# Will this change to a Trainium2 kernel pass its check?

The kernel runs 3 model parts in a row (glmedge, zamba, falcon3) on the 8 cores of one Trainium2 chip. It is written with Tile and Bass and kept as a source tree under src/, which a build step joins into one file. The check builds it, runs it in the instruction-level simulator with the race detector on, and compares the outputs with a reference. The source before the change passes.

## The change

~~~diff
--- a/src/common/vectors.py
+++ b/src/common/vectors.py
@@ -3,29 +3,29 @@
 PLAN = [
     ("rows", "const", 4864, [32, 128], BF16), ("vec", "const", 5120, [128, 32], F32), ("heads", "const", 5248, [128, 3, 8], BF16),
     ("gain", "const", 5312, [128, 16], BF16), ("gainf", "const", 5344, [128, 16], F32), ("wdt", "const", 5408, [128, 16, 8], BF16),
-    ("cosn", "const", 5664, [128, 3, 32], BF16), ("sinn", "const", 5856, [128, 3, 32], BF16), ("xown", "state", 12288, [128, 3, 256], BF16),
+    ("cosn", "const", 5664, [128, 3, 32], BF16), ("sinn", "const", 5856, [128, 3, 32], BF16),
 ]
 GM, ZA, GO, FA, COS, SIN, TAPS = 0, 2, 4, 8, 10, 11, 12
-SMALL = 16 * 12
+SMALL = 16 * 11
 def gain(k):
     k.sp.dma_start(out=k.t.gain[:], in_=k.ins["glmedge_g_a"].rearrange("(p k) -> p k", k=16)).then_inc(k.s.early, 16)
 def angles(k):
     for tile, name in ((k.t.cosn, "cos"), (k.t.sinn, "sin")):
         k.sp.dma_start(out=tile[:], in_=k.ins["glmedge_" + name].rearrange("(p b) i -> p b i", b=3)).then_inc(k.s.angles, 16)
+def taps(k):
+    pid, taps = k.act.partition_id(), k.ins["zamba_taps"]
+    rows = k.t.rows[TAPS:TAPS + 20, :]
+    k.act.dma_start(out=rows[0:16], in_=taps[:, bass.ds(pid * 512, 512)].rearrange("j (b c) -> b j c", b=4)).then_inc(k.s.small, 16)
+    pg = taps[:, 4096:4608].rearrange("j (i c) -> j i c", i=2)[:, :, bass.ds(pid // 2 * 64, 64)]
+    k.act.dma_start(out=rows[16:20].rearrange("j (i c) -> j i c", i=2), in_=pg).then_inc(k.s.small, 16)
 def load(k):
     t, ins = k.t, k.ins
     put = lambda out, source: k.sp.dma_start(out=out, in_=source).then_inc(k.s.small, 16)
-    put(t.xown[:], ins["glmedge_x"].rearrange("(b p) d -> p b d", p=128)[:, :, bass.ds(k.pid * 256, 256)])
     for row, n, name in ((GM, 2, "glmedge_g_m"), (ZA, 2, "zamba_g_a"), (GO, 4, "zamba_g_o"), (FA, 2, "falcon3_g_a")):
         put(t.rows[row:row + n, :], ins[name].rearrange("(m p) -> m p", p=128))
     yield
     put(t.rows[COS:COS + 1, :], ins["falcon3_cos"][:, :])
     put(t.rows[SIN:SIN + 1, :], ins["falcon3_sin"][:, :])
-    taps, pair = ins["zamba_taps"], k.pid // 2
-    put(t.rows[TAPS:TAPS + 16, :], taps[:, bass.ds(k.pid * 512, 512)].rearrange("j (b c) -> b j c", b=4))
-    pg = taps[:, 4096:4608].rearrange("j (i c) -> j i c", i=2)[:, :, bass.ds(pair * 64, 64)]
-    put(t.rows[TAPS + 16:TAPS + 20, :].rearrange("j (i c) -> j i c", i=2), pg)
-    yield
     for i, name in enumerate(("dt_bias", "a_log", "skip")):
         put(t.heads[:, i, :], ins["zamba_" + name][:].unsqueeze(0).to_broadcast([128, 8]))
     yield
--- a/src/glmedge/order.py
+++ b/src/glmedge/order.py
@@ -28,15 +28,18 @@
     attend(k, 0)
     qkv.project(k, 2, qkv.V)
     qkv.rotate(k, 1)
+    prep.turn_own(k)
     attention.transpose(k, 0)
     qkv.project(k, 2, qkv.Q0)
     attention.mix(k, 0)
     prep.own(k)
-    attend(k, 1)
+    attention.scores(k, 1)
     qkv.project(k, 2, qkv.Q1)
+    attention.exponents(k, 1)
     qkv.values(k, 2)
+    attention.divide(k, 1)
+    qkv.rotate(k, 2)
     attention.transpose(k, 1)
-    qkv.rotate(k, 2)
     attention.mix(k, 1)
     attend(k, 2)
     oproj.project(k, 0)
--- a/src/glmedge/prep.py
+++ b/src/glmedge/prep.py
@@ -1,3 +1,4 @@
+import concourse.bass as bass
 from src.common import consts, norm, vectors
 from src.common.types import AF, BF16, OP
 from src.glmedge import config
@@ -52,12 +53,13 @@
     last.then_inc(s.tab_pe, 1)
     k.act.wait_ge(s.tab_pe, 1)
     k.act.copy(t.tables[:].rearrange("p i (q b) -> p i b q", b=3), half[:, 0:768].rearrange("p (i b q) -> p i b q", i=2, b=3)).then_inc(s.tab_act, 1)
+def turn_own(k):
+    t, half = k.t, k.bank[5][:].bitcast(BF16)
+    for m in range(2):
+        for b in range(3):
+            k.pe.transpose(half[:, m * 384 + b * 128:m * 384 + (b + 1) * 128], t.x[:, b, bass.ds(k.own * 256 + m * 128, 128)], t.ident[:])
 def own(k):
     t, s, half = k.t, k.s, k.bank[5][:].bitcast(BF16)
-    k.pe.wait_ge(s.small, vectors.SMALL)
-    for m in range(2):
-        for b in range(3):
-            k.pe.transpose(half[:, m * 384 + b * 128:m * 384 + (b + 1) * 128], t.xown[:, b, m * 128:(m + 1) * 128], t.ident[:])
     vectors.turn(k, half[:, 768:800])
     k.act.wait_ge(s.vec_pe, 1)
     k.act.copy(t.vec[:], half[:, 768:800]).then_inc(s.own_act, 1)
--- a/src/schedule.py
+++ b/src/schedule.py
@@ -19,13 +19,16 @@
     prep.fetch(k, 1)
     stream.emit(k, [kv])
     prep.fetch(k, 2)
-    k.pid = k.sp.partition_id()
     stream.emit(k, [q])
     vectors.angles(k)
     small = vectors.load(k)
-    for load in (o, gate, up):
+    for load in (o, gate):
         stream.emit(k, [load])
         next(small)
+    stream.emit(k, [up])
+    vectors.taps(k)
+    k.own = k.pe.partition_id()
+    k.pid = k.sp.partition_id()
     for layer_loads in (zloads.pair, loads.late, vectors.steps, zloads.early, floads.keys, zloads.last, floads.loads, floads.last):
         stream.emit(k, layer_loads(k))
     k.act.preload_act_table_set(norm.TABLE)
~~~

## Review

Nothing has been printed yet beyond the change itself, which drops the tile xown, moves the taps loads to the act queue and lowers SMALL by 16. This look asks what order src/schedule.py gives to the loads, to the layers and to the engines, and what stands ahead of the moved taps loads on the act engine.

~~~text
$ cat -n src/schedule.py | sed -n '1,80p'
1	from src.common import consts, exchange, norm, outputs, stream, vectors
2	from src.common.kernel import Kernel
3	from src.glmedge import down, loads, prep
4	from src.glmedge import order as glmedge
5	from src.falcon3 import attend, final, keys, tokens
6	from src.falcon3 import loads as floads
7	from src.falcon3 import oproj as foproj
8	from src.falcon3 import qkv as fqkv
9	from src.zamba import conv, dt, gate, link, project, scan
10	from src.zamba import loads as zloads
11	from src.zamba import oproj as zoproj
12	from src.zamba import prep as zprep
13	FRONT, REAR = (0, 1), (2, 3)
14	def start(k):
15	    kv, q = loads.first(k)
16	    o, gate, up = loads.early(k)
17	    prep.fetch(k, 0)
18	    vectors.gain(k)
19	    prep.fetch(k, 1)
20	    stream.emit(k, [kv])
21	    prep.fetch(k, 2)
22	    k.pid = k.sp.partition_id()
23	    stream.emit(k, [q])
24	    vectors.angles(k)
25	    small = vectors.load(k)
26	    for load in (o, gate, up):
27	        stream.emit(k, [load])
28	        next(small)
29	    for layer_loads in (zloads.pair, loads.late, vectors.steps, zloads.early, floads.keys, zloads.last, floads.loads, floads.last):
30	        stream.emit(k, layer_loads(k))
31	    k.act.preload_act_table_set(norm.TABLE)
32	    exchange.enter(k)
33	    consts.emit(k)
34	    prep.gain(k)
35	def zamba_front(k):
36	    project.statistics(k, 0)
37	    project.project(k, 0, 0)
38	    down.hand_over(k, 1)
39	    project.project(k, 0, 1)
40	    dt.project(k, 0)
41	    project.spread(k, 0)
42	    project.scale(k, 0)
43	    project.gate(k, 0, 0)
44	    down.add(k, 2)
45	    down.tell(k)
46	    project.gate(k, 0, 1)
47	    down.hand_over(k, 2)
48	    for b in range(2):
49	        down.store(k, b)
50	    project.statistics(k, 1)
51	    for part in range(2):
52	        project.project(k, 1, part)
53	    dt.project(k, 1)
54	    project.spread(k, 1)
55	    project.scale(k, 1)
56	    zprep.factors(k)
57	    project.gate_scale(k, 0)
58	    for part in range(2):
59	        project.gate(k, 1, part)
60	    project.statistics(k, 2)
61	    for part in range(2):
62	        project.project(k, 2, part)
63	    dt.project(k, 2)
64	    dt.softplus(k)
65	    project.spread(k, 2)
66	    project.scale(k, 2)
67	    project.gate_scale(k, 1)
68	    down.store(k, 2)
69	    dt.run(k)
70	    for i in range(4):
71	        conv.convolve(k, i)
72	    dt.turn(k)
73	    for i in range(4, 6):
74	        conv.convolve(k, i)
75	    link.products(k)
76	def zamba_back(k):
77	    turn = lambda *which: [keys.turn(k, i) for i in which]
78	    for g in range(2):
79	        scan.fade(k, 0, g, 0)
80	    for r in range(3):
~~~

Nothing of the prep code has been printed yet beyond the change. This look asks how src/glmedge/prep.py uses bank 5, the tile x and the semaphores around the function own.

~~~text
$ cat -n src/glmedge/prep.py | sed -n '1,80p'
1	from src.common import consts, norm, vectors
2	from src.common.types import AF, BF16, OP
3	from src.glmedge import config
4	BANKS = (0, 1, 6, 7)
5	def fetch(k, b):
6	    sem = (k.s.x0, k.s.x1, k.s.x2)[b]
7	    k.sp.dma_start(out=k.t.x[:, b, :], in_=k.ins["glmedge_x"][b * 128:(b + 1) * 128, :]).then_inc(sem, 16)
8	def gain(k):
9	    t, s = k.t, k.s
10	    k.dve.wait_ge(s.early, 16)
11	    k.dve.tensor_copy(t.gainf[:], t.gain[:]).then_inc(s.tab_dve, 1)
12	def double(k):
13	    t, s = k.t, k.s
14	    k.dve.wait_ge(s.angles, 32)
15	    for to, of in ((t.cosd, t.cosn), (t.sind, t.sinn)):
16	        k.dve.tensor_copy(to[:, :, 0:64].rearrange("p b (i two) -> p b i two", two=2), of[:].unsqueeze(3).to_broadcast([128, 3, 32, 2])).then_inc(s.tab_dve, 1)
17	def transpose(k, b):
18	    t, s = k.t, k.s
19	    chunks = t.x[:, b, :].rearrange("p (q k) -> p q k", k=16)
20	    if b == 0:
21	        k.pe.wait_ge(s.const_dve, consts.IDENT)
22	        k.dve.wait_ge(s.tab_dve, 1)
23	    k.pe.wait_ge((s.x0, s.x1, s.x2)[b], 16)
24	    for g in range(4):
25	        n, half = 4 * b + g, k.bank[BANKS[g]][:].bitcast(BF16)
26	        if n >= 4:
27	            k.pe.wait_ge(s.prep_dve, n - 3)
28	        for i in range(4):
29	            last = k.pe.transpose(half[:, i * 128:(i + 1) * 128], chunks[:, :, 4 * g + i], t.ident[:])
30	        last.then_inc(s.prep_pe, 1)
31	        k.dve.wait_ge(s.prep_pe, n + 1)
32	        k.dve.tensor_tensor(out=t.xg[:, 4 * g:4 * g + 4, b * 128:(b + 1) * 128], in0=half[:, 0:512].rearrange("p (i t) -> p i t", i=4),
33	                            in1=t.gainf[:, 4 * g:4 * g + 4].unsqueeze(2).to_broadcast([128, 4, 128]), op=OP.mult).then_inc(s.prep_dve, 1)
34	def statistics(k, b):
35	    k.act.wait_ge((k.s.x0, k.s.x1, k.s.x2)[b], 16)
36	    k.act.wait_ge(k.s.stat_act, b)
37	    k.act.activation(k.t.junk[:], k.t.x[:, b, :], AF.Square, accum_out=k.t.ss[:, b:b + 1]).then_inc(k.s.stat_act, 1)
38	    k.act.wait_ge(k.s.stat_act, b + 1)
39	    k.act.wait_ge(k.s.const_dve, consts.IDENT)
40	    norm.root(k, slice(b, b + 1), config.FEATURES, config.EPS, 2 * b)
41	def scale_tables(k):
42	    k.dve.wait_ge(k.s.tab_act, 1)
43	    k.dve.wait_ge(k.s.bc_act, 3)
44	    rows = k.t.bc[:, 0:3, :].rearrange("p b t -> p (b t)").unsqueeze(1).to_broadcast([128, 2, 384])
45	    k.dve.tensor_tensor(out=k.t.tables[:], in0=k.t.tables[:], in1=rows, op=OP.mult).then_inc(k.s.tab_dve, 1)
46	def turn_tables(k):
47	    t, s, half = k.t, k.s, k.bank[4][:].bitcast(BF16)
48	    k.pe.wait_ge(s.tab_dve, 3)
49	    for i, of in enumerate((t.cosd, t.sind)):
50	        for b in range(3):
51	            last = k.pe.transpose(half[:, (3 * i + b) * 128:(3 * i + b + 1) * 128], of[:, b, :], t.ident[:])
52	    last.then_inc(s.tab_pe, 1)
53	    k.act.wait_ge(s.tab_pe, 1)
54	    k.act.copy(t.tables[:].rearrange("p i (q b) -> p i b q", b=3), half[:, 0:768].rearrange("p (i b q) -> p i b q", i=2, b=3)).then_inc(s.tab_act, 1)
55	def own(k):
56	    t, s, half = k.t, k.s, k.bank[5][:].bitcast(BF16)
57	    k.pe.wait_ge(s.small, vectors.SMALL)
58	    for m in range(2):
59	        for b in range(3):
60	            k.pe.transpose(half[:, m * 384 + b * 128:m * 384 + (b + 1) * 128], t.xown[:, b, m * 128:(m + 1) * 128], t.ident[:])
61	    vectors.turn(k, half[:, 768:800])
62	    k.act.wait_ge(s.vec_pe, 1)
63	    k.act.copy(t.vec[:], half[:, 768:800]).then_inc(s.own_act, 1)
64	    k.act.copy(t.xT[:], half[:, 0:768].rearrange("p (m t) -> p m t", m=2)).then_inc(s.own_act, 1)
65	    k.pool.wait_ge(s.own_act, 2)
66	    for m in range(2):
67	        k.pool.tensor_scalar(out=t.xTg[:, m, :], in0=t.xT[:, m, :], scalar1=t.vec[:, vectors.GM + m:vectors.GM + m + 1], scalar2=None, op0=OP.mult).then_inc(s.own_pool, 1)
~~~

Nothing of the order of the first layer has been printed yet beyond the change. This look asks what src/glmedge/order.py calls before and after the moved steps.

~~~text
$ cat -n src/glmedge/order.py | sed -n '1,80p'
1	from src.common import clock, norm
2	from src.glmedge import attention, down, ffn, oproj, prep, qkv
3	from src.zamba import prep as zprep
4	FRONT, REAR = (0, 1), (2, 3)
5	def emit(k):
6	    clock.keep(k, 24, 7)
7	    for b in range(2):
8	        prep.transpose(k, b)
9	        prep.statistics(k, b)
10	    qkv.project(k, 0, qkv.K)
11	    qkv.project(k, 0, qkv.V)
12	    prep.transpose(k, 2)
13	    prep.statistics(k, 2)
14	    qkv.project(k, 1, qkv.K)
15	    qkv.project(k, 1, qkv.V)
16	    qkv.project(k, 0, qkv.Q0)
17	    qkv.project(k, 0, qkv.Q1)
18	    prep.double(k)
19	    prep.turn_tables(k)
20	    norm.spread(k, 0, 5, 6, 3)
21	    prep.scale_tables(k)
22	    qkv.values(k, 0)
23	    qkv.project(k, 1, qkv.Q0)
24	    qkv.rotate(k, 0)
25	    qkv.project(k, 1, qkv.Q1)
26	    qkv.values(k, 1)
27	    qkv.project(k, 2, qkv.K)
28	    attend(k, 0)
29	    qkv.project(k, 2, qkv.V)
30	    qkv.rotate(k, 1)
31	    attention.transpose(k, 0)
32	    qkv.project(k, 2, qkv.Q0)
33	    attention.mix(k, 0)
34	    prep.own(k)
35	    attend(k, 1)
36	    qkv.project(k, 2, qkv.Q1)
37	    qkv.values(k, 2)
38	    attention.transpose(k, 1)
39	    qkv.rotate(k, 2)
40	    attention.mix(k, 1)
41	    attend(k, 2)
42	    oproj.project(k, 0)
43	    oproj.residual(k, 0)
44	    attention.transpose(k, 2)
45	    oproj.hand_over(k, 0)
46	    attention.mix(k, 2)
47	    for b in (1, 2):
48	        oproj.project(k, b)
49	        oproj.residual(k, b)
50	        oproj.hand_over(k, b)
51	    oproj.tell(k)
52	    feed(k, 0)
53	    feed(k, 1)
54	    feed(k, 2)
55	    feed(k, 3)
56	    feed(k, 4)
57	    down.project(k, 0, FRONT + REAR)
58	    feed(k, 5)
59	    zprep.emit(k)
60	    down.project(k, 1, FRONT + REAR)
61	    down.add(k, 0)
62	    down.project(k, 2, (0,))
63	    down.hand_over(k, 0)
64	    down.project(k, 2, (1, 2, 3))
65	    down.add(k, 1)
66	def attend(k, b):
67	    attention.scores(k, b)
68	    attention.exponents(k, b)
69	    attention.divide(k, b)
70	def feed(k, f):
71	    if f < 3:
72	        ffn.statistics(k, f)
73	    for up in range(2):
74	        ffn.project(k, f, up)
75	    if f < 3:
76	        ffn.spread(k, f)
77	    ffn.activate(k, f)
~~~

The prep source showed the wait on small at prep.py line 57. Hazards named: bank 5 overwritten earlier by turn_own, the tile x overwritten or unready, small count reached early, and banks of the reordered attention steps. This look asks what the rest of vectors.py loads and waits for.

~~~text
$ cat -n src/common/vectors.py | sed -n '1,70p'
1	import concourse.bass as bass
2	from src.common.types import BF16, F32
3	PLAN = [
4	    ("rows", "const", 4864, [32, 128], BF16), ("vec", "const", 5120, [128, 32], F32), ("heads", "const", 5248, [128, 3, 8], BF16),
5	    ("gain", "const", 5312, [128, 16], BF16), ("gainf", "const", 5344, [128, 16], F32), ("wdt", "const", 5408, [128, 16, 8], BF16),
6	    ("cosn", "const", 5664, [128, 3, 32], BF16), ("sinn", "const", 5856, [128, 3, 32], BF16), ("xown", "state", 12288, [128, 3, 256], BF16),
7	]
8	GM, ZA, GO, FA, COS, SIN, TAPS = 0, 2, 4, 8, 10, 11, 12
9	SMALL = 16 * 12
10	def gain(k):
11	    k.sp.dma_start(out=k.t.gain[:], in_=k.ins["glmedge_g_a"].rearrange("(p k) -> p k", k=16)).then_inc(k.s.early, 16)
12	def angles(k):
13	    for tile, name in ((k.t.cosn, "cos"), (k.t.sinn, "sin")):
14	        k.sp.dma_start(out=tile[:], in_=k.ins["glmedge_" + name].rearrange("(p b) i -> p b i", b=3)).then_inc(k.s.angles, 16)
15	def load(k):
16	    t, ins = k.t, k.ins
17	    put = lambda out, source: k.sp.dma_start(out=out, in_=source).then_inc(k.s.small, 16)
18	    put(t.xown[:], ins["glmedge_x"].rearrange("(b p) d -> p b d", p=128)[:, :, bass.ds(k.pid * 256, 256)])
19	    for row, n, name in ((GM, 2, "glmedge_g_m"), (ZA, 2, "zamba_g_a"), (GO, 4, "zamba_g_o"), (FA, 2, "falcon3_g_a")):
20	        put(t.rows[row:row + n, :], ins[name].rearrange("(m p) -> m p", p=128))
21	    yield
22	    put(t.rows[COS:COS + 1, :], ins["falcon3_cos"][:, :])
23	    put(t.rows[SIN:SIN + 1, :], ins["falcon3_sin"][:, :])
24	    taps, pair = ins["zamba_taps"], k.pid // 2
25	    put(t.rows[TAPS:TAPS + 16, :], taps[:, bass.ds(k.pid * 512, 512)].rearrange("j (b c) -> b j c", b=4))
26	    pg = taps[:, 4096:4608].rearrange("j (i c) -> j i c", i=2)[:, :, bass.ds(pair * 64, 64)]
27	    put(t.rows[TAPS + 16:TAPS + 20, :].rearrange("j (i c) -> j i c", i=2), pg)
28	    yield
29	    for i, name in enumerate(("dt_bias", "a_log", "skip")):
30	        put(t.heads[:, i, :], ins["zamba_" + name][:].unsqueeze(0).to_broadcast([128, 8]))
31	    yield
32	def steps(k):
33	    k.sp.dma_start(out=k.t.wdt[:], in_=k.ins["zamba_w_dt"].rearrange("(k p) c -> p k c", p=128)).then_inc(k.s.steps, 16)
34	    return []
35	def turn(k, half):
36	    k.pe.wait_ge(k.s.small, SMALL)
37	    k.pe.transpose(half, k.t.rows[:], k.t.ident[0:32, 0:32]).then_inc(k.s.vec_pe, 1)
~~~

The diff of order.py moves exponents, divide and transpose of block 1 and rotate of block 2. This look asks which banks, tiles and waits src/glmedge/attention.py gives to each of these steps.

~~~text
$ cat -n src/glmedge/attention.py | sed -n '1,80p'
1	from src.common import consts, exchange, softmax
2	from src.common.types import BF16
3	from src.glmedge import config
4	def scores(k, b):
5	    t, s, n = k.t, k.s, (b + 1) * 128
6	    if b == 0:
7	        k.pe.wait_ge(s.const_pool, consts.MASKS)
8	        k.pe.wait_ge(s.prep_dve, 12)
9	    k.pe.wait_ge(s.qkv_dve, 3 * b + 3)
10	    for h in range(2):
11	        ps, u = k.bank[6 + h], 2 * b + h
12	        if b > 0:
13	            k.pe.wait_ge(s.att_act, u - 1)
14	        k.pe.matmul(ps[:, :n], t.rot[:, 1 + h, b * 128:(b + 1) * 128], t.rot[:, 0, :n], start=True, stop=False)
15	        k.pe.matmul(ps[:, n - 128:n], t.ident[:], t.mask[:], start=False, stop=True).then_inc(s.att_pe, 1)
16	def exponents(k, b):
17	    t, s, n, two = k.t, k.s, (b + 1) * 128, slice(2 * b, 2 * b + 2)
18	    k.dve.wait_ge(s.att_pe, 2 * b + 2)
19	    softmax.shift(k, k.psum[:, 6:8, 0:n], [t.stat[:, i, two] for i in range(4)], config.SCALE, s.att_max, 2 * b)
20	    k.act.wait_ge(s.att_max, 2 * b + 2)
21	    for u in (2 * b, 2 * b + 1):
22	        softmax.exponent(k, t.p[:, u, :n], k.bank[6 + u % 2][:, :n], t.stat[:, 1, u:u + 1], t.stat[:, 2, u:u + 1], config.SCALE).then_inc(s.att_act, 1)
23	def divide(k, b):
24	    t, s, n, two = k.t, k.s, (b + 1) * 128, slice(2 * b, 2 * b + 2)
25	    k.dve.wait_ge(s.att_act, 2 * b + 2)
26	    rows = [(t.p[:, u, :n], t.stat[:, 3, u:u + 1]) for u in (2 * b, 2 * b + 1)]
27	    softmax.divide(k, rows, [t.stat[:, i, two] for i in range(4)], s.att_dve, 3 * b)
28	def transpose(k, b):
29	    t, s, half = k.t, k.s, k.bank[0][:].bitcast(BF16)
30	    k.pe.wait_ge(s.prep_dve, 12)
31	    k.pe.wait_ge(s.att_pt, b)
32	    for h in range(2):
33	        k.pe.wait_ge(s.att_dve, 3 * b + h + 2)
34	        for r in range(b + 1):
35	            last = k.pe.transpose(half[:, h * 384 + r * 128:h * 384 + (r + 1) * 128], t.p[:, 2 * b + h, r * 128:(r + 1) * 128], t.ident[:])
36	    last.then_inc(s.att_tp, 1)
37	    k.act.wait_ge(s.att_tp, b + 1)
38	    k.act.copy(t.pT[:, :, 0:b + 1, b * 128:(b + 1) * 128], half[:, 0:768].rearrange("p (h r t) -> p h r t", h=2, r=3)[:, :, 0:b + 1, :]).then_inc(s.att_pt, 1)
39	def mix(k, b):
40	    t, s, ps = k.t, k.s, k.bank[1]
41	    k.pe.wait_ge(s.v_act, b + 1)
42	    k.pe.wait_ge(s.att_mix, b)
43	    k.pe.wait_ge(s.att_pt, b + 1)
44	    for h in range(2):
45	        for r in range(b + 1):
46	            last = k.pe.matmul(ps[:, h * 128:(h + 1) * 128], t.v[:, r, :], t.pT[:, h, r, b * 128:(b + 1) * 128], start=r == 0, stop=r == b)
47	    last.then_inc(s.att_pv, 1)
48	    k.act.wait_ge(s.att_pv, b + 1)
49	    k.act.copy(t.m_mix[:, b, :], ps[:, 0:256]).then_inc(s.att_mix, 1)
50	    k.pool.wait_ge(s.att_mix, b + 1)
51	    if b == 0:
52	        k.pool.wait_ge(s.entered, 16)
53	    exchange.send(k, exchange.MIX, b, t.m_mix[:, b, :], s.sent)
~~~

The order file showed project of Q1, values and rotate of block 2 around the moved attention steps. This look asks which banks, tiles and waits src/glmedge/qkv.py gives to project, values and rotate.

~~~text
$ cat -n src/glmedge/qkv.py | sed -n '1,80p'
1	from src.common import consts, matmul, stream
2	from src.common.types import AF, OP
3	from src.glmedge import plan
4	K, Q0, Q1, V = range(4)
5	def project(k, b, i):
6	    t, s, ps = k.t, k.s, k.bank[2 + b % 2]
7	    kv, q = stream.view(k, plan.WKV, 2, 16, 128), stream.view(k, plan.WQ, 16, 256)
8	    x, out = t.xg[:, :, b * 128:(b + 1) * 128], ps[:, i * 128:(i + 1) * 128]
9	    if i == K:
10	        if b == 0:
11	            k.pe.wait_ge(s.full[plan.WKV], 32)
12	        elif b == 2:
13	            k.pe.wait_ge(s.v_act, 1)
14	        k.pe.wait_ge(s.prep_dve, 4 * b + 4)
15	    elif (i, b) == (Q0, 0):
16	        k.pe.wait_ge(s.full[plan.WQ], 32)
17	    if i == V:
18	        matmul.run(k, out, [(x[:, c, :], kv[:, 1, c, :]) for c in range(16)])
19	        return
20	    w = kv[:, 0] if i == K else q[:, :, i * 128 - 128:i * 128]
21	    last = matmul.run(k, out, [(w[:, c, :], x[:, c, :]) for c in range(16)])
22	    if i < Q1:
23	        return
24	    last.then_inc(s.qkv_pe, 1)
25	    k.act.wait_ge(s.qkv_pe, b + 1)
26	    if b == 2:
27	        k.act.wait_ge(s.qkv_dve, 3)
28	    k.act.copy(t.raw[:, b % 2], ps[:, 0:384].rearrange("p (i t) -> p i t", i=3)).then_inc(s.qkv_act, 1)
29	def rotate(k, b):
30	    t, s, ps = k.t, k.s, k.bank[4]
31	    three, cols = [128, 3, 128], slice(b * 128, (b + 1) * 128)
32	    table = lambda i: t.tables[:, i, cols].unsqueeze(1).to_broadcast(three)
33	    k.pe.wait_ge(s.const_dve, consts.PERM)
34	    k.pe.wait_ge(s.tab_act, 1)
35	    k.pe.wait_ge(s.qkv_act, b + 1)
36	    k.pe.wait_ge(s.qkv_dve, 3 * b)
37	    k.pe.matmul(ps[:, 0:384], t.perm[:], t.raw[:, b % 2].rearrange("p i t -> p (i t)"), start=True, stop=True).then_inc(s.perm_pe, 1)
38	    k.dve.wait_ge(s.qkv_act, b + 1)
39	    k.dve.wait_ge(s.tab_dve, 4)
40	    k.dve.wait_ge(s.qkv_dve, 3 * b)
41	    k.dve.tensor_tensor(out=t.ra[:], in0=t.raw[:, b % 2], in1=table(0), op=OP.mult).then_inc(s.qkv_dve, 1)
42	    k.dve.wait_ge(s.perm_pe, b + 1)
43	    k.dve.tensor_tensor(out=t.rb[:], in0=ps[:, 0:384].rearrange("p (i t) -> p i t", i=3), in1=table(1), op=OP.mult).then_inc(s.qkv_dve, 1)
44	    k.dve.wait_ge(s.qkv_dve, 3 * b + 2)
45	    k.dve.tensor_tensor(out=t.rot[:, :, cols], in0=t.ra[:], in1=t.rb[:], op=OP.add).then_inc(s.qkv_dve, 1)
46	def values(k, b):
47	    k.act.wait_ge(k.s.norm_act, 2 * b + 2)
48	    k.act.activation(k.t.v[:, b, :], k.bank[2 + b % 2][:, 384:512], AF.Copy, scale=k.t.rs[:, b:b + 1]).then_inc(k.s.v_act, 1)
~~~

The change removes the tile xown placed at 12288 and reads the tile x later. This look asks where the plans of tiles in src place the tile x and the other tiles, and who lies at the same bytes.

~~~text
$ grep -rnE '"(x|rows|vec|xT|xTg|heads|half|ident)", "|t\.x\[|t\.x\b|t\.rows|"state"' src
src/common/norm.py:4:    ("ss", "state", 13824, [128, 12], F32), ("rs", "state", 13888, [128, 12], F32), ("eight", "state", 13952, [128, 8], F32),
src/common/norm.py:5:    ("bc", "state", 9216, [128, 6, 128], F32),
src/common/outputs.py:3:PLAN = [("nat", "state", 12288, [128, 3, 256], BF16)]
src/common/arena.py:16:    "const": (CONST, STATE), "state": (STATE, MESSAGE), "message": (MESSAGE, GATHER), "gather": (GATHER, WEIGHTS),
src/common/consts.py:3:    ("ident", "const", 0, [128, 128], BF16), ("identf", "const", 256, [128, 128], F32), ("tri", "const", 768, [128, 128], F32),
src/common/vectors.py:4:    ("rows", "const", 4864, [32, 128], BF16), ("vec", "const", 5120, [128, 32], F32), ("heads", "const", 5248, [128, 3, 8], BF16),
src/common/vectors.py:6:    ("cosn", "const", 5664, [128, 3, 32], BF16), ("sinn", "const", 5856, [128, 3, 32], BF16), ("xown", "state", 12288, [128, 3, 256], BF16),
src/common/vectors.py:20:        put(t.rows[row:row + n, :], ins[name].rearrange("(m p) -> m p", p=128))
src/common/vectors.py:22:    put(t.rows[COS:COS + 1, :], ins["falcon3_cos"][:, :])
src/common/vectors.py:23:    put(t.rows[SIN:SIN + 1, :], ins["falcon3_sin"][:, :])
src/common/vectors.py:25:    put(t.rows[TAPS:TAPS + 16, :], taps[:, bass.ds(k.pid * 512, 512)].rearrange("j (b c) -> b j c", b=4))
src/common/vectors.py:27:    put(t.rows[TAPS + 16:TAPS + 20, :].rearrange("j (i c) -> j i c", i=2), pg)
src/common/vectors.py:37:    k.pe.transpose(half, k.t.rows[:], k.t.ident[0:32, 0:32]).then_inc(k.s.vec_pe, 1)
src/zamba/plan.py:9:    ("ga", "state", 0, [128, 512], BF16), ("gg", "state", 1024, [128, 512], BF16), ("gq", "state", 2048, [128, 4, 128], BF16),
src/zamba/plan.py:10:    ("zy", "state", 3072, [128, 2, 128], F32), ("nrun", "state", 4096, [128, 384], BF16), ("th", "state", 4864, [128, 512], BF16),
src/zamba/plan.py:11:    ("dx", "state", 5888, [128, 3, 8], F32), ("dl", "state", 5984, [128, 3, 8], F32), ("dt", "state", 6080, [128, 3, 8], F32),
src/zamba/plan.py:12:    ("dh", "state", 6176, [128, 3, 8], F32), ("da", "state", 6272, [128, 3, 8], F32), ("dr", "state", 6368, [128, 3, 8], F32),
src/zamba/plan.py:13:    ("split", "state", 6464, [128, 2, 3, 24], BF16), ("ea", "state", 6752, [128, 8], F32), ("skip", "state", 6784, [128, 4], BF16),
src/zamba/plan.py:14:    ("go", "state", 6816, [128, 4], BF16), ("run", "state", 6848, [128, 384], BF16),
src/glmedge/plan.py:3:    ("x", "gather", 12384, [128, 3, 2048], BF16), ("xg", "gather", 24768, [128, 16, 384], BF16),
src/glmedge/plan.py:4:    ("xT", "state", 0, [128, 2, 384], BF16), ("xTg", "state", 1536, [128, 2, 384], F32), ("x1", "state", 4608, [128, 2, 384], F32),
src/glmedge/plan.py:5:    ("x2", "state", 7680, [128, 2, 384], BF16), ("hid", "message", 12928, [128, 6, 384], BF16),
src/glmedge/prep.py:7:    k.sp.dma_start(out=k.t.x[:, b, :], in_=k.ins["glmedge_x"][b * 128:(b + 1) * 128, :]).then_inc(sem, 16)
src/glmedge/prep.py:19:    chunks = t.x[:, b, :].rearrange("p (q k) -> p q k", k=16)
src/glmedge/prep.py:37:    k.act.activation(k.t.junk[:], k.t.x[:, b, :], AF.Square, accum_out=k.t.ss[:, b:b + 1]).then_inc(k.s.stat_act, 1)
~~~

The prep source showed bank 5 used by prep.own, and order.py line 20 gives norm.spread the bank number 5. This look asks who writes and reads bank 5 in norm.spread and which semaphore marks its end.

~~~text
$ cat -n src/common/norm.py | sed -n '1,45p'
1	from src.common.types import AF, F32
2	TABLE = "natural_log_exp_and_others"
3	PLAN = [
4	    ("ss", "state", 13824, [128, 12], F32), ("rs", "state", 13888, [128, 12], F32), ("eight", "state", 13952, [128, 8], F32),
5	    ("bc", "state", 9216, [128, 6, 128], F32),
6	]
7	def eps_tile(k, eps):
8	    return {1e-6: k.t.eps6, 1e-5: k.t.eps5}[eps]
9	def gathered(k, n, parts, width, eps):
10	    k.act.wait_ge(k.s.norm_act, 3 * n - 3)
11	    k.act.activation(k.t.eight[:], parts, AF.Copy, accum_out=k.t.ss[:, n:n + 1]).then_inc(k.s.norm_act, 1)
12	    root(k, slice(n, n + 1), width, eps, 3 * n - 2)
13	def root(k, cols, width, eps, before):
14	    t, s = k.t, k.s
15	    k.act.wait_ge(s.norm_act, before)
16	    k.act.activation(t.rs[:, cols], t.ss[:, cols], AF.Ln, bias=eps_tile(k, eps)[:], scale=1.0 / width).then_inc(s.norm_act, 1)
17	    k.act.wait_ge(s.norm_act, before + 1)
18	    k.act.activation(t.rs[:, cols], t.rs[:, cols], AF.Exp, scale=-0.5).then_inc(s.norm_act, 1)
19	def spread(k, n, bank, ready, count=1, first=0):
20	    t, s, ps = k.t, k.s, k.bank[bank][:, first:first + 128 * count]
21	    k.pe.wait_ge(s.norm_act, ready)
22	    k.pe.wait_ge(s.bc_act, n)
23	    for i in range(count):
24	        last = k.pe.matmul(ps[:, i * 128:(i + 1) * 128], t.rs[:, n + i:n + i + 1].to_broadcast([128, 128]), t.identf[:], start=True, stop=True)
25	    last.then_inc(s.norm_pe, count)
26	    k.act.wait_ge(s.norm_pe, n + count)
27	    k.act.copy(t.bc[:, n % 6:n % 6 + count, :], ps.rearrange("p (i t) -> p i t", i=count)).then_inc(s.bc_act, count)
28	def partial(k, squares, out, last=True):
29	    blocks = squares.shape[1]
30	    for m in range(blocks):
31	        ins = k.pe.matmul(out, squares[:, m, :], k.t.ones[:, 0:1], start=m == 0, stop=m == blocks - 1)
32	    if last:
33	        ins.then_inc(k.s.ss_pe, 1)
34	def attach(k, count, ps, message):
35	    k.dve.wait_ge(k.s.ss_pe, count)
36	    k.dve.tensor_copy(message.bitcast(F32), ps).then_inc(k.s.ss_dve, 1)
~~~

The plan lines showed the tile x in the gather region at offset 12384. The attention source showed attention.mix ending in exchange.send on the message MIX after a wait on entered. This look asks where src/common/exchange.py lands the messages of peers and what holds a peer back.

~~~text
$ cat -n src/common/exchange.py | sed -n '1,80p'
1	from src.common.types import BF16, F32, GROUPS, I32
2	MIX, X1, PART, X2, ZPART = range(5)
3	KIND = ("mix", "x1", "part", "x2", "zpart")
4	TO_EACH = (False, False, True, False, True)
5	WIDTH = (256, 258, 258, 258, 258)
6	BYTES = 3 * 3 * 8 * 258 * 2
7	SPARE = 12384
8	CREDITS = 2
9	PLAN = [
10	    ("g_mix", "gather", 0, [128, 3, 8, 256], BF16), ("g_x2", "gather", 0, [128, 3, 8, 258], BF16),
11	    ("g_x1", "gather", 12384, [128, 3, 8, 258], BF16), ("g_part", "gather", 24768, [128, 3, 8, 258], BF16),
12	    ("m_mix", "message", 0, [128, 3, 256], BF16), ("m_x1", "message", 1536, [128, 3, 258], BF16),
13	    ("m_x2", "message", 3104, [128, 3, 258], BF16), ("m_part", "message", 4672, [128, 2, 8, 258], BF16),
14	]
15	def place(k, kind, b):
16	    return (k.t.g_mix, k.t.g_x1, k.t.g_part, k.t.g_x2, k.t.g_part)[kind][:, b]
17	def sums(k, kind, b):
18	    return place(k, kind, b)[:, :, 256:258].bitcast(F32).rearrange("p r o -> p (r o)")
19	def enter(k):
20	    k.pool.remote_sem_update_broadcast(k.s.entered, k.s.told, bir_kernel_barrier=GROUPS)
21	def to_all(k, out, message, here, sent):
22	    k.pool.remote_dma_broadcast_einops(out.bitcast(I32), message.bitcast(I32), remote_sem=here, local_sem=sent, repeat="R p c -> S p R c")
23	def to_columns(k, out, message, here, sent):
24	    k.pool.remote_dma_broadcast_einops(out.bitcast(I32), message.bitcast(I32), remote_sem=here, local_sem=sent, repeat="R p c -> S p (R c)")
25	def to_each(k, out, message, here, sent):
26	    k.pool.remote_dma_broadcast_einops(out.bitcast(I32), message.bitcast(I32), remote_sem=here, local_sem=sent, rearrange="R p S c -> S p R c")
27	def send(k, kind, b, message, sent):
28	    out, here = place(k, kind, b)[:, :, 0:message.shape[-1]], k.s.recv[kind][b]
29	    if TO_EACH[kind]:
30	        to_each(k, out, message, here, sent)
31	    else:
32	        to_all(k, out, message, here, sent)
33	def tell(k, c, kind):
34	    k.pool.remote_sem_update_broadcast(k.s.credit[c], k.s.told, release=[place(k, kind, b) for b in range(3)])
~~~

Exchange.py showed g_x1 in gather at 12384, the offset of x. It did not hold a peer back by itself, since send has no wait of its own. This look asks what src/glmedge/oproj.py waits for before it sends X1 into the bytes of x.

~~~text
$ cat -n src/glmedge/oproj.py | sed -n '1,50p'
1	from src.common import exchange, matmul, norm, stream, vectors
2	from src.common.types import AF, OP
3	from src.glmedge import plan
4	def bank(k, b):
5	    return k.bank[3 - b % 2]
6	def _squares(k, b):
7	    return k.t.sq[:, b % 2]
8	def project(k, b):
9	    s, w = k.s, stream.view(k, plan.WO, 16, 256)
10	    if b == 0:
11	        k.pe.wait_ge(s.full[plan.WO], 32)
12	    k.pe.wait_ge(s.v_act, (2, 3, 3)[b])
13	    if b == 2:
14	        k.pe.wait_ge(s.oproj_dve, 3)
15	    k.pe.wait_ge(s.recv[exchange.MIX][b], 16)
16	    heads = exchange.place(k, exchange.MIX, b)
17	    for m in range(2):
18	        pairs = [(w[:, c, m * 128:(m + 1) * 128], heads[:, c // 2, c % 2 * 128:c % 2 * 128 + 128]) for c in range(16)]
19	        last = matmul.run(k, bank(k, b)[:, m * 128:(m + 1) * 128], pairs)
20	    last.then_inc(s.oproj_pe, 1)
21	def residual(k, b):
22	    t, s, cols, ps = k.t, k.s, slice(b * 128, (b + 1) * 128), bank(k, b)
23	    k.dve.wait_ge(s.own_pool, 2)
24	    k.dve.wait_ge(s.oproj_pe, b + 1)
25	    k.dve.tensor_tensor(out=t.x1[:, :, cols], in0=ps[:, 0:256].rearrange("p (m t) -> p m t", m=2), in1=t.xT[:, :, cols], op=OP.add).then_inc(s.oproj_dve, 1)
26	    for m in range(2):
27	        k.dve.scalar_tensor_tensor(out=t.m_x1[:, b, m * 128:(m + 1) * 128], in0=ps[:, m * 128:(m + 1) * 128], scalar=t.vec[:, vectors.GM + m:vectors.GM + m + 1],
28	                                   in1=t.xTg[:, m, cols], op0=OP.mult, op1=OP.add).then_inc(s.oproj_dve, 1)
29	    k.act.wait_ge(s.oproj_dve, 3 * b + 1)
30	    if b == 2:
31	        k.act.wait_ge(s.ss_pe, 1)
32	    k.act.activation(_squares(k, b), t.x1[:, :, cols], AF.Square).then_inc(s.oproj_act, 1)
33	def hand_over(k, b):
34	    s, ps = k.s, k.bank[5][:, 448 + b:449 + b]
35	    if b == 0:
36	        k.pe.wait_ge(s.own_act, 2)
37	    k.pe.wait_ge(s.oproj_act, b + 1)
38	    norm.partial(k, _squares(k, b), ps)
39	    norm.attach(k, b + 1, ps, k.t.m_x1[:, b, 256:])
40	    k.pool.wait_ge(s.ss_dve, b + 1)
41	    exchange.send(k, exchange.X1, b, k.t.m_x1[:, b, :], s.sent)
42	def tell(k):
43	    k.pool.wait_ge(k.s.oproj_pe, 3)
44	    exchange.tell(k, 0, exchange.MIX)
~~~

The memory, count and order hazards were worked through on lines that were read; the register offset on the PE stays open. What does the check print for the changed kernel?

## Verdict

1. The change drops xown, reads x at a register offset on the PE in turn_own, moves the taps loads to the act queue and reorders block 1.
2. x shares gather 12384 with g_x1. turn_own stands before mix(0) on the PE; att_pv, act, att_mix and pool then send MIX 0 (attention.py 44-53). A peer's X1 needs recv MIX (glmedge/oproj.py 15), its matmuls read the slots of all eight cores, so x is read first.
3. x is ready: the PE waited x0, x1 and x2 (prep.py 23).
4. Bank 5: the copy to bc gives bc_act 3, then scale_tables gives tab_dve 4, rotate(0) waits for it and scores(0) waits qkv_dve 3, ahead of turn_own. The PE steps between turn_own and own use banks 0, 1 and 2.
5. small: 4 + 2 + 3 + 2 = 11 loads of 16, equal to SMALL, so the wait needs each; two next calls reach both yields.
6. Block 1: the raw copy needs qkv_pe 3, the exponents att_max 4, rotate(2) qkv_act 3 and qkv_dve 6, transpose(1) att_dve 5 and 6; DVE order is kept. No cycle; banks 2, 4, 6 and 7 keep their waits.
7. Open: PE support for a register offset in a transpose. It weighs most, and likely holds.

Forecast: passes.

## The check

~~~text
tile_stack_glmedge_zamba_falcon3.py: 46 modules, 1616 lines
Relative error of output 0 in the simulator: 4.443e-03
Relative error of output 1 in the simulator: 6.790e-03
Relative error of output 2 in the simulator: 7.848e-03
1 passed
~~~

## What the pass rests on

The check answered with a pass on all three outputs, which also settles the register offset on the PE. The choice that weighs most is the place of turn_own ahead of mix(0), since x shares gather 12384 with g_x1. Does the race detector report x and g_x1 when turn_own follows mix(0) and all else stays?

turn_own reads x at gather 12384, where g_x1 receives X1. Standing ahead of mix(0) on the PE, it is finished before att_pv lets act and pool send MIX 0, and a peer needs that message in oproj.project(k, 0) before it can send X1 of block 0. After mix(0), MIX 0 no longer vouches for the read; a peer's X1 of block 0 is then unordered with it. Block 0 of x spans 4096 bytes and of g_x1 4128, from the same start, so the detector should report a data race.

~~~diff
--- a/src/glmedge/order.py
+++ b/src/glmedge/order.py
@@ -28,10 +28,10 @@
     attend(k, 0)
     qkv.project(k, 2, qkv.V)
     qkv.rotate(k, 1)
-    prep.turn_own(k)
     attention.transpose(k, 0)
     qkv.project(k, 2, qkv.Q0)
     attention.mix(k, 0)
+    prep.turn_own(k)
     prep.own(k)
     attention.scores(k, 1)
     qkv.project(k, 2, qkv.Q1)
~~~

Data race: a RaceCondition between the PE transposes of turn_own that read block 0 of x and a peer's X1 write into g_x1, with no deadlock and no refusal at the build.

~~~text
tile_stack_glmedge_zamba_falcon3.py: 46 modules, 1616 lines
E   concourse.bass_interp.WorkerRaceCondition: Worker process crashed during simulation: 1 (exit code 1), 2 (exit code 1), 3 (exit code 1), 4 (exit code 1), 5 (exit code 1), 6 (exit code 1), 7 (exit code 1), 8 (exit code 1)
E   Worker 1 raised bass_rust.RaceCondition: Multi-core race on timed_kernel/g_x1_119: prior op issued by core 0, current op issued by core 7 (detected on core 0)
E   WRITE(timed_kernel/g_x1_119) without proper synchronization with prior op READ(timed_kernel/x_128) which is core 0 PE instruction #269, but this WRITE is only synchronized with core 0 PE instructions through #267.
E   Prior Instruction I-753 :  PE Matmult out=[dt.bfloat16@psum_set+5248:[[8192, 128], [1, 128]]] in=[dt.bfloat16@timed_kernel/ident_94_set:[[128, 128], [1, 128]], dt.bfloat16@timed_kernel/x_128_set:R[PE_tmp_4460][[6144, 128], [1, 128]]] start_tensor_calc=True stop_tensor_calc=True is_transpose=True tile_size=(128, 128) tile_position=(0, 0)  layer=timed_kernel
E   Current Instruction I-920 :  PL RemoteDMABroadcastHostgenTriggerAnt wait:S[ss_dve]>=1 out=[dt.int32@timed_kernel/g_x1_119_set:[[3096, 128], [1, 1032]]] in=[dt.int32@timed_kernel/m_x1_122_set:[[387, 128], [1, 129]]] contiguous_bytes=516 remote_sem=216 remote_sem_name=recv_x10 local_sem_update=SyncUpdate(sync_type='semaphore', id=194, ant_name='sent', update_mode='sem-add-imm', update_value=16, update_reg=None) src_stride_d=0 src_stride_i=262144 src_stride_j=0 dst_stride_s=516 dst_stride_i=262144 dst_stride_j=0 dim_i=128 dim_j=1 dst_shared=False cce=0 cce_dtype=0 replica_group_size=8 port_peer_only=False  layer=timed_kernel
E   Prior READ AP: PhysicalAccessPattern(ap=[[6144, 128], [1, 128]], offset=2048, dtype=dt.bfloat16, dynamic_ap_info=None, memref='timed_kernel/x_128', memsetref='timed_kernel/x_128_set', shape_register=None, bass_ap=None)
E   Current WRITE AP: PhysicalAccessPattern(ap=[[3096, 128], [1, 129]], offset=903, dtype=dt.int32, dynamic_ap_info=None, memref='timed_kernel/g_x1_119', memsetref='timed_kernel/g_x1_119_set', shape_register=None, bass_ap=None)
E   Shadow view of prior READ:331
E   Shadow view of current WRITE:545
E   Prior Instruction Traceback:
E     File "test_sim_stack_glmedge_zamba_falcon3.py", line 1161, in test_tile_stack_glmedge_zamba_falcon3
E       _rtest()
E     File "test_sim_stack_glmedge_zamba_falcon3.py", line 867, in test_tile_stack_glmedge_zamba_falcon3
E       _ret = tile_stack_glmedge_zamba_falcon3_kernel(tc, ins, outs)
E     File "src/main.py:16, in tile_stack_glmedge_zamba_falcon3_kernel
E       schedule__run(tc, ins, outs)
E     File "src/schedule.py:150, in schedule__run
E       glmedge_order__emit(k)
E     File "src/glmedge/order.py:34, in glmedge_order__emit
E       glmedge_prep__turn_own(k)
E     File "src/glmedge/prep.py:60, in glmedge_prep__turn_own
E       k.pe.transpose(half[:, m * 384 + b * 128:m * 384 + (b + 1) * 128], t.x[:, b, glmedge_prep__bass.ds(k.own * 256 + m * 128, 128)], t.ident[:])
E   Current Instruction Traceback:
E     File "test_sim_stack_glmedge_zamba_falcon3.py", line 1161, in test_tile_stack_glmedge_zamba_falcon3
E       _rtest()
E     File "test_sim_stack_glmedge_zamba_falcon3.py", line 867, in test_tile_stack_glmedge_zamba_falcon3
E       _ret = tile_stack_glmedge_zamba_falcon3_kernel(tc, ins, outs)
E     File "src/main.py:16, in tile_stack_glmedge_zamba_falcon3_kernel
E       schedule__run(tc, ins, outs)
E     File "src/schedule.py:150, in schedule__run
E       glmedge_order__emit(k)
E     File "src/glmedge/order.py:48, in glmedge_order__emit
E       glmedge_oproj__hand_over(k, 0)
E     File "src/glmedge/oproj.py:41, in glmedge_oproj__hand_over
E       common_exchange__send(k, common_exchange__X1, b, k.t.m_x1[:, b, :], s.sent)
E     File "src/common/exchange.py:32, in common_exchange__send
E       common_exchange__to_all(k, out, message, here, sent)
E     File "src/common/exchange.py:22, in common_exchange__to_all
E       k.pool.remote_dma_broadcast_einops(out.bitcast(common_types__I32), message.bitcast(common_types__I32), remote_sem=here, local_sem=sent, repeat="R p c -> S p R c")
E     File "concourse/bass.py", line 830, in remote_dma_broadcast_einops
E   (The other workers' errors are in this exception's `raised`, and on stderr.)
1 failed
~~~

## Why

The tile x and the receive tile g_x1 both start at gather 12384. In the passing order, turn_own (src/glmedge/prep.py) reads x on the PE ahead of mix(0); att_pv and att_mix then precede the send of MIX 0, which a peer's oproj.project(k, 0) awaits through recv before its X1 of block 0. Moving turn_own behind mix(0) gave a RaceCondition between these tiles. The runs do not isolate the other edits.

The try's forecast named reads of block 0 of x; the printed race, detected on core 0, has a read that starts at element 2048, byte 4096, in block 1, while core 7's X1 write of block 0 covers bytes 3612 to 4127.

In these runs, PE reads of x ahead of mix(0) held, and a read of turn_own behind it raced with a peer's X1 write.

Read before the verdict: src/schedule.py:1-80, src/glmedge/prep.py:1-80, src/glmedge/order.py:1-80, src/common/vectors.py:1-70, src/glmedge/attention.py:1-80, src/glmedge/qkv.py:1-80, src/common/norm.py:1-45, src/common/exchange.py:1-80, src/glmedge/oproj.py:1-50.
